# Will this change to a Trainium2 kernel pass its check?

The kernel runs 4 model parts in a row (aimv2, gmlpb, mamba370, rnnt) on the 8 cores of one Trainium2 chip. It is written with Tile and Bass and kept as a source tree under src/, which a build step joins into one file. The check builds it, runs it in the instruction-level simulator with the race detector on, and compares the outputs with a reference. The source before the change passes.

## The change

~~~diff
--- a/src/aimv2/front.py
+++ b/src/aimv2/front.py
@@ -126,5 +126,5 @@
             flips = [lambda sec, n=n, step=step: step(sec, self.s[n][:, 0:FREE], self.cs[n]) for n, step in enumerate(own)]
             self.rounds(SPLIT, ROWS + 2, Filler(flips))
 SPLIT = 8
-LAG = 3
+LAG = 2
 
--- a/src/common/stream.py
+++ b/src/common/stream.py
@@ -11,15 +11,22 @@
         self.count, self.gate = 0, None
     def hold(self, gate):
         self.gate = gate
-    def load(self, tile, *pairs):
+    def load(self, tile, *pairs, flight=None):
         env, sync, sem = self.env, self.env.nc.sync, self.sems[self.count % RING]
         with env.tc.tile_critical(name=f"load{self.count}", done={(sem, 16 * len(pairs)): [tile]}):
             if self.gate is not None:
                 sync.wait_ge(self.gate.sem, 1)
-            for out, in_ in pairs:
+            for n, (out, in_) in enumerate(pairs):
+                if flight and n >= flight:
+                    sync.wait_ge(sem, 16 * (n + 1 - flight))
                 sync.dma_start(out=out, in_=in_).then_inc(sem, 16)
         self.count, self.gate = self.count + 1, None
         return tile
+FLIGHT = 3
+def pieces(out, src, n):
+    k = out.shape[1]
+    edges = [k * i // n for i in range(n + 1)]
+    return [(out[:, lo:hi], src[:, lo:hi]) for lo, hi in zip(edges, edges[1:])]
 def tiles(ap, p=128):
     return ap.rearrange("(k p) m -> p k m", p=p)
 
--- a/src/gmlpb/weights.py
+++ b/src/gmlpb/weights.py
@@ -1,7 +1,7 @@
 from src.common import tokens
 from src.common.env import ALU, AXIS_X, BF16, F32
 from src.common.pe import flips, product
-from src.common.stream import tiles
+from src.common.stream import FLIGHT, pieces, tiles
 from src.common.vectors import Columns, rows_of
 from src.gmlpb.config import DIM, FT, HALF, K, OWN, TOKENS, U, WIDE
 TILES = TOKENS // 128
@@ -17,7 +17,7 @@
     src = tiles(env.ins["gmlpb_w_in0"][:])
     if name == "out":
         w = env.keep("g.wout", [OWN, U, DIM], BF16)
-        env.stream.load(w, (w[:], tiles(env.ins["gmlpb_w_out0"][:], OWN)))
+        env.stream.load(w, *pieces(w[:], tiles(env.ins["gmlpb_w_out0"][:], OWN), 4), flight=FLIGHT)
     else:
         lo = {"side": HALF, "main": 0}[name]
         w = env.keep("g.w" + name, [128, K, HALF], BF16)
--- a/src/mamba370/weights.py
+++ b/src/mamba370/weights.py
@@ -1,7 +1,7 @@
 from concourse import bass
 from src.common.env import ACT, ALU, BF16, F32
 from src.common.pe import matmul
-from src.common.stream import tiles
+from src.common.stream import FLIGHT, pieces, tiles
 from src.common.vectors import Columns, rows_of
 from src.mamba370.config import DIM, KJ, KO, OWN_HEADS, T, TAPS, UT, VAL, VT
 FOLDED = (("m.wu", "m.wue", UT * 128), ("m.wz", "m.wze", VAL), ("m.wdt", "m.wdte", OWN_HEADS))
@@ -38,7 +38,8 @@
 def load_out(env, half):
     n = KO // 2
     w = env.tile(f"m.wo{half}", [128, n, DIM], BF16)
-    env.stream.load(w, (w[:], tiles(env.ins["mamba370_w_o"][128 * n * half : 128 * n * (half + 1)])))
+    src = tiles(env.ins["mamba370_w_o"][128 * n * half : 128 * n * (half + 1)])
+    env.stream.load(w, *pieces(w[:], src, 8 if half else 1), flight=FLIGHT)
     env.kept.setdefault("m.wo", []).append(w)
 def diagonals(env):
     vec, table, ident = env["m.vec"], env["m.cols"], env["c.ident"]
--- a/src/rnnt/weights.py
+++ b/src/rnnt/weights.py
@@ -1,6 +1,6 @@
 from src.common.env import BF16
 from src.common.pe import flips
-from src.common.stream import tiles
+from src.common.stream import FLIGHT, pieces, tiles
 from src.common.vectors import Columns, rows_of
 from src.rnnt.config import DIM, GATES, K, SEQS, U, UP
 BIAS = {"b_in": (0, GATES), "b_mup": (GATES, UP), "b_mdown": (GATES + UP, DIM), "b_o": (GATES + UP + DIM, DIM)}
@@ -23,5 +23,5 @@
     shapes = {"w_in": ("r.win", K, GATES), "w_back": ("r.wback", K, GATES), "w_o": ("r.wo", K, DIM), "w_mup": ("r.wup", K, UP), "w_mdown": ("r.wdown", U, DIM)}
     key, k, m = shapes[name]
     t = env.keep(key, [128, k, m], BF16)
-    env.stream.load(t, (t[:], tiles(env.ins["rnnt_" + name][:])))
+    env.stream.load(t, *pieces(t[:], tiles(env.ins["rnnt_" + name][:]), 8 if k > K else 4), flight=2 if name in ("w_mup", "w_mdown") else FLIGHT)
 
--- a/src/schedule.py
+++ b/src/schedule.py
@@ -34,9 +34,9 @@
     norms.constants(env)
     consts.upper(env, 512)
     embed.columns(env)
-    loads.rows(env, 0, 4)
+    loads.rows(env, 0, 3)
     loads.qkv(env)
-    loads.rows(env, 4, 10)
+    loads.rows(env, 3, 10)
     loads.wo(env)
     loads.gate_up(env, 0, 0)
     loads.gate_up(env, 0, 1)
~~~

## Review

The diff adds a wait on the load's own semaphore between pieces in Stream.load of src/common/stream.py, and the semaphore comes from self.sems[self.count % RING]. This read asks what RING is, how the semaphores are made, and whether their counts are cleared between two loads that share one.

~~~text
$ cat -n src/common/stream.py | sed -n '1,60p'
1	RING = 12
2	class Gate:
3	    def __init__(self, env, name):
4	        self.sem = env.tc.alloc_semaphore(f"gate_{name}")
5	    def open(self, sec, engine):
6	        sec.engine(engine).nop().then_inc(self.sem, 1)
7	class Stream:
8	    def __init__(self, env):
9	        self.env = env
10	        self.sems = [env.tc.alloc_semaphore(f"load{n}") for n in range(RING)]
11	        self.count, self.gate = 0, None
12	    def hold(self, gate):
13	        self.gate = gate
14	    def load(self, tile, *pairs):
15	        env, sync, sem = self.env, self.env.nc.sync, self.sems[self.count % RING]
16	        with env.tc.tile_critical(name=f"load{self.count}", done={(sem, 16 * len(pairs)): [tile]}):
17	            if self.gate is not None:
18	                sync.wait_ge(self.gate.sem, 1)
19	            for out, in_ in pairs:
20	                sync.dma_start(out=out, in_=in_).then_inc(sem, 16)
21	        self.count, self.gate = self.count + 1, None
22	        return tile
23	def tiles(ap, p=128):
24	    return ap.rearrange("(k p) m -> p k m", p=p)
~~~

RING is 12, and lines 1 to 24 show no clear of a load semaphore, so a thirteenth load takes the semaphore of the first. The new inner wait uses the absolute count 16 * (n + 1 - flight). This search asks where tile_critical and its done argument are defined in the library, to learn whether that count starts at zero on reuse.

~~~text
$ grep -rnE 'tile_critical|done_sem|def .*\bdone\b' lib/concourse
(library or docs, not printed)
~~~

The search pointed to lib/concourse/tile_rust.pyi, where tile_critical is declared at line 849. This read asks what done means there: whether each section's semaphore count starts at zero, and what a wait on that same semaphore inside the section may do.

~~~text
$ cat -n lib/concourse/tile_rust.pyi | sed -n '846,925p'
(library or docs, not printed)
~~~

The stub at lines 849 to 855 gives only the type of done, so the base count on reuse and the legality of an inner wait stay open. This search asks which pages of docs/ state the rules for done, for semaphores in a critical section, and for several DMA increments on one semaphore.

~~~text
$ grep -rnE 'done=|done`|several DMAs|DMAs? .*(same|one) semaphore|partial(ly)? .*(wait|semaphore|count)|semaphore race|in flight|outstanding' docs
(library or docs, not printed)
~~~

The search pointed to docs/trainium-docs/programming-models/02-tile.md lines 118 to 172 and docs/trainium-docs/engines/05-dma-engines.md line 152. Hazards now named: an inner count met by another DMA's increments, a stale count on semaphore reuse, the sync queue blocking, and the row reordering. This read asks how a wait inside a done section counts and when the section's engines hold.

~~~text
$ cat -n docs/trainium-docs/programming-models/02-tile.md | sed -n '116,176p'
(library or docs, not printed)
~~~

The search also pointed to docs/trainium-docs/engines/05-dma-engines.md line 152, which treats two DMAs on one semaphore. This read asks what increments a DMA makes one by one, whether waits between overlapping DMAs count as a fault, and whether DMAs on one queue land in order.

~~~text
$ cat -n docs/trainium-docs/engines/05-dma-engines.md | sed -n '138,176p'
(library or docs, not printed)
~~~

Page 02-tile.md lines 147, 157 and 174 show that, until the context closes, the counts of a semaphore listed in done, the body's constant wait_ge included, are rebased to the section's entry, and that increments, except those from other cores, wait for the previous section's count. Page 05-dma-engines.md line 152 says that while a second DMA on the same semaphore is in flight, the count due to the first can be reached before all of the first one's data is there. This search asks how the race detector treats such a middle wait.

~~~text
$ grep -rnE '[Ss]emaphore race|sem_race|SemaphoreRace|semaphore_race|ambiguous (wait|semaphore)|racy (wait|inc)|race_detect.*sem|wait.*(could|can|may) be (met|satisfied)' lib/concourse
(library or docs, not printed)
~~~

The search gave the name SemaphoreRace, among others at lib/concourse/race_detector.pyi line 42 and race_detector.py line 11, but no rule, so the rule is still open. This read asks what race_detector.pyi states around that line about a wait value and the several DMA increments that might meet it.

~~~text
$ cat -n lib/concourse/race_detector.pyi | sed -n '1,80p'
(library or docs, not printed)
~~~

The stub's lines 1 to 80 give SemaphoreRace no rule, so how a middle wait is treated stays open. This search asks which documentation lines state what the simulator's race detector does with a wait on a semaphore that several DMAs of one queue increment.

~~~text
$ grep -rnE '([Rr]ace detector|[Dd]etector|[Ss]imulator).{0,160}(semaphore|increment|same queue|one queue|wait)|increments?.{0,120}(unordered|not ordered|in order|any order)|One semaphore per' docs
(library or docs, not printed)
~~~

Line 152 of 05-dma-engines.md stays the nearest text; no listed line states the detector's rule, so that hazard stays open and weighed by line 152. This search turns to the other hunks: where is LAG used, where does loads.rows live, who takes a held gate, and where in src/ is a load semaphore waited on?

~~~text
$ grep -rnE '\bLAG\b|def rows\(|loads\.rows|\.hold\(|stream\.load\(|\.wait_ge\(|stream\.sems|load_out\(' src
src/aimv2/front.py:86:                if i == LAG - 1:
src/aimv2/front.py:88:                if i >= LAG:
src/aimv2/front.py:89:                    self.embed(i - LAG, keys, queries, values)
src/aimv2/front.py:90:            for i in range(ROWS - LAG, ROWS - 2):
src/aimv2/front.py:129:LAG = 3
src/aimv2/weights.py:8:def rows(env, first, last):
src/aimv2/weights.py:12:        env.stream.load(xs[i], (xs[i][:], env.ins["aimv2_x"][128 * i : 128 * (i + 1), :]))
src/aimv2/weights.py:15:    env.stream.load(w, *((w[:, n], env.ins["aimv2_w_" + name][:].rearrange("(p k) m -> p k m", k=K)) for n, name in ((1, "k"), (0, "q"), (2, "v"))))
src/aimv2/weights.py:18:    env.stream.load(w, (w[:], tiles(env.ins["aimv2_w_o"][:])))
src/aimv2/weights.py:22:    env.stream.load(t, (t[:], tiles(env.ins["aimv2_w_" + name][:, lo:hi])))
src/aimv2/weights.py:27:    env.stream.load(w, (w[:], tiles(env.ins["aimv2_w_down"][:])[:, lo:hi]))
src/aimv2/back.py:95:def rows(env, which, first, last, bank):
src/schedule.py:37:    loads.rows(env, 0, 4)
src/schedule.py:39:    loads.rows(env, 4, 10)
src/schedule.py:64:    env.stream.hold(arrived)
src/schedule.py:82:    mamba_weights.load_out(env, 0)
src/schedule.py:97:    env.stream.hold(arrived)
src/schedule.py:118:    env.stream.hold(arrived)
src/schedule.py:119:    mamba_weights.load_out(env, 1)
src/schedule.py:126:    env.stream.hold(arrived)
src/common/section.py:60:            self.eng[e].wait_ge(self.sem[other], count)
src/common/stream.py:18:                sync.wait_ge(self.gate.sem, 1)
src/gmlpb/weights.py:20:        env.stream.load(w, (w[:], tiles(env.ins["gmlpb_w_out0"][:], OWN)))
src/gmlpb/weights.py:24:        env.stream.load(w, (w[:], src[:, :, lo : lo + HALF]))
src/gmlpb/weights.py:28:    env.stream.load(raw, (raw[:], tiles(w[:])))
src/gmlpb/outer.py:39:def rows(env):
src/mamba370/leave.py:38:    def rows(sec, half):
src/mamba370/weights.py:33:    env.stream.load(wu, (wu[:, :, 0:VAL], own), (wu[:, :, VAL:], tiles(ins["mamba370_w_u"][:, 2048:2304])))
src/mamba370/weights.py:36:        env.stream.load(w, (w[:], tiles(ins["mamba370_" + name][:])))
src/mamba370/weights.py:38:def load_out(env, half):
src/mamba370/weights.py:41:    env.stream.load(w, (w[:], tiles(env.ins["mamba370_w_o"][128 * n * half : 128 * n * (half + 1)])))
src/rnnt/weights.py:26:    env.stream.load(t, (t[:], tiles(env.ins["rnnt_" + name][:])))
~~~

The search showed LAG at lines 86, 88, 89, 90 and 129 of src/aimv2/front.py, and in src/ no wait on a load semaphore inside Stream.load, which waits only on a gate at line 18. This read asks which rows the loop touches with LAG at 2 and what it waits on before each embed.

~~~text
$ cat -n src/aimv2/front.py | sed -n '52,129p'
52	    def evacuate(self, which, g, ps, cps, e):
53	        at, n = FREE * g, WIDTHS[g]
54	        ps = ps[:, 0:n]
55	        if which == 2:
56	            self.copy(e, [cps], [self.cv[g]], self.v[:, 4 * g : 4 * g + n // 128, :], ps.rearrange("p (b e) -> p b e", e=128))
57	        elif which == 1:
58	            self.copy(e, [cps], [self.ck[g]], self.k[:, at : at + n], ps)
59	        elif e == "act":
60	            self.sec.do(e, [cps], [self.cq[g]], "mul", out=self.q[:, at : at + n], in_=ps, mul=SCALE)
61	        else:
62	            self.sec.do(e, [cps], [self.cq[g]], "tensor_scalar", out=self.q[:, at : at + n], in0=ps, scalar1=SCALE, scalar2=None, op0=ALU.mult)
63	    def group(self, which, g, ps, cps, e):
64	        for i in range(4 * g, 4 * g + WIDTHS[g] // 128):
65	            self.project(which, i, ps, cps)
66	        self.evacuate(which, g, ps, cps, e)
67	    def thirds(self):
68	        third = lambda n, g: self.s[n][:, FREE * g : FREE * (g + 1)]
69	        keys = [(third(0, 0), self.cs[0]), (third(0, 1), self.cs[0]), (third(0, 2), self.cs2[0])]
70	        return keys, (third(1, 0), self.cs[1]), [(third(1, 1), self.cs[1]), (third(1, 2), self.cs2[1]), (third(1, 0), self.cs[1])]
71	    def emit_embed(self):
72	        with Section(self.env, "embed") as self.sec:
73	            self.cells(self.sec)
74	            keys, queries, values = self.thirds()
75	            self.warm()
76	            for i in range(3):
77	                self.square(i)
78	            self.scale(0)
79	            for i in range(ROWS):
80	                if i + 1 < ROWS:
81	                    self.scale(i + 1)
82	                self.flip(i)
83	                if i + 3 < ROWS:
84	                    self.square(i + 3)
85	                self.keep(i)
86	                if i == LAG - 1:
87	                    self.fold()
88	                if i >= LAG:
89	                    self.embed(i - LAG, keys, queries, values)
90	            for i in range(ROWS - LAG, ROWS - 2):
91	                self.embed(i, keys, queries, values)
92	            for i in (ROWS - 2, ROWS - 1):
93	                self.project(1, i, *keys[2])
94	            for g, e in enumerate(("act", "dve", "act")):
95	                self.evacuate(1, g, *keys[g], e)
96	    def embed(self, i, keys, queries, values):
97	        self.project(1, i, *keys[i // 4])
98	        if i < 4:
99	            self.project(0, i, *queries)
100	        self.project(2, i, *values[i // 4])
101	        if i == 3:
102	            self.evacuate(0, 0, *queries, "act")
103	            self.evacuate(2, 0, *values[0], "dve")
104	    def emit(self, filler):
105	        with Section(self.env, "front") as self.sec:
106	            self.cells(self.sec)
107	            _, _, values = self.thirds()
108	            self.scores(0)
109	            self.evacuate(2, 1, *values[1], "act")
110	            for i in (ROWS - 2, ROWS - 1):
111	                self.project(2, i, *values[2])
112	            self.evacuate(2, 2, *values[2], "act")
113	            self.top(0)
114	            self.scores(1)
115	            self.exp(0)
116	            self.group(0, 1, self.t[1], self.ct[1], "act")
117	            self.top(1)
118	            self.exp(1)
119	            self.divide(0)
120	            self.scores(2)
121	            self.group(0, 2, self.t[0], self.ct[0], "dve")
122	            self.rounds(0, SPLIT, filler)
123	    def emit_rest(self, own):
124	        with Section(self.env, "front2") as self.sec:
125	            Attend.cells(self, self.sec)
126	            flips = [lambda sec, n=n, step=step: step(sec, self.s[n][:, 0:FREE], self.cs[n]) for n, step in enumerate(own)]
127	            self.rounds(SPLIT, ROWS + 2, Filler(flips))
128	SPLIT = 8
129	LAG = 3
~~~

Lines 79 to 91 of front.py show that LAG at 2 issues the same embeds, all but the last one loop step earlier; loop waits were not shown there. Still open: the row split, whose body in src/aimv2/weights.py was not read, and the detector. This search asks what lib/concourse comments say of the detector and several DMA increments on one semaphore.

~~~text
$ grep -rnE '([Rr]ace detector|detector).{0,120}(sem|inc|DMA|wait|count)|(intermediate|partial|middle) (count|value|wait)|(share|sharing|shared) (one|a) semaphore|(DMAs|increments).{0,60}(any order|out of order|in flight).{0,60}(sem|count|wait)' lib/concourse
(library or docs, not printed)
~~~

The last search showed no line that states the detector's rule for middle waits; that rule stays unread. Bodies of loads.rows and fold are also unread. Which result does the check give for the changed kernel?

## Verdict

1. The change cuts several loads into pieces on one semaphore and puts waits between them in Stream.load. It also sets LAG to 2 and moves one row load behind qkv.
2. Before, stream.py lines 17 to 20 waited only on the gate; Tile's readers waited for the full count, 16 * len(pairs), which only all pieces together can reach.
3. Reuse after RING = 12 loads: 02-tile.md lines 147 and 157 rebase the body's wait_ge to the entry count and hold increments for the previous section. A stale count is closed by these lines.
4. Blocking: each new wait needs 16 * (n + 1 - flight), from n pieces already issued ahead on sync. It ends, so no cycle comes from it.
5. LAG: front.py lines 79 to 91 issue the same embeds, all but the last one loop step earlier. The bodies of fold, flip and loads.rows (aimv2/weights.py line 8) were not read, so this part stays open; a failure there is less likely.
6. The heaviest risk: at n = 3 with flight 3, the wait is for 16 while three DMAs, each adding 16, are in flight. 05-dma-engines.md line 152 says such a count can be filled by a later DMA's early completions. With flight 2 the wait for 16 has two candidates. No line orders these increments before the wait.
7. The detector's rule was not read. It likely reports this wait as one that different increments can meet.

Forecast: semaphore race.

## The check

~~~text
tile_stack_aimv2_gmlpb_mamba370_rnnt.py: 41 modules, 1906 lines
E   concourse.bass_interp.WorkerRaceCondition: Worker process crashed during simulation: 1 (exit code 1), 2 (exit code 1), 3 (exit code 1), 4 (exit code 1), 5 (exit code 1), 6 (exit code 1), 7 (exit code 1), 8 (exit code 1)
E   Worker 1 raised bass_rust.SemaphoreRace: SP (I-3155) waits for semaphore $112 load11 >= 48, which can be met by SP (I-3151) (incremented it to 48) and also by SP (I-3153) (incremented it to 80): on hardware the wait may pass after either.
E   (The other workers' errors are in this exception's `raised`, and on stderr.)
1 failed
~~~

## Finding the cause

The result settled the open detector question: SP (I-3155) waits for load11 >= 48, which I-3151 (to 48) and I-3153 (to 80) can both meet. This search asks which other places in src/ read the stream's count or sems or RING, or allocate semaphores, since a cure may give each flight slot a semaphore.

~~~text
$ grep -rnE 'stream\.count|\.sems\b|\bRING\b|alloc_semaphore|Stream\(|flight|FLIGHT|\.count\b' src
src/schedule.py:28:        env.stream = Stream(env)
src/common/section.py:13:        self.eng, self.sem, self.count = {}, {}, {}
src/common/section.py:22:                self.env.lanes[key] = self.env.tc.alloc_semaphore(f"steps_{e}{self.lane}")
src/common/section.py:23:            self.sem[e], self.count[e] = self.env.lanes[key], 0
src/common/section.py:37:                self.done.setdefault((self.sem[e], self.count[e]), [])
src/common/section.py:74:        self.count[e] += 1
src/common/section.py:76:            c.readers[e] = self.count[e]
src/common/section.py:78:            c.wrote, c.readers = (e, self.count[e]), {}
src/common/stream.py:1:RING = 12
src/common/stream.py:4:        self.sem = env.tc.alloc_semaphore(f"gate_{name}")
src/common/stream.py:10:        self.sems = [env.tc.alloc_semaphore(f"load{n}") for n in range(RING)]
src/common/stream.py:11:        self.count, self.gate = 0, None
src/common/stream.py:14:    def load(self, tile, *pairs, flight=None):
src/common/stream.py:15:        env, sync, sem = self.env, self.env.nc.sync, self.sems[self.count % RING]
src/common/stream.py:16:        with env.tc.tile_critical(name=f"load{self.count}", done={(sem, 16 * len(pairs)): [tile]}):
src/common/stream.py:20:                if flight and n >= flight:
src/common/stream.py:21:                    sync.wait_ge(sem, 16 * (n + 1 - flight))
src/common/stream.py:23:        self.count, self.gate = self.count + 1, None
src/common/stream.py:25:FLIGHT = 3
src/common/exchange.py:14:        (recv,) = self.cc.sems
src/common/exchange.py:29:        cc, (recv,) = self.cc, self.cc.sems
src/gmlpb/weights.py:4:from src.common.stream import FLIGHT, pieces, tiles
src/gmlpb/weights.py:20:        env.stream.load(w, *pieces(w[:], tiles(env.ins["gmlpb_w_out0"][:], OWN), 4), flight=FLIGHT)
src/mamba370/weights.py:4:from src.common.stream import FLIGHT, pieces, tiles
src/mamba370/weights.py:42:    env.stream.load(w, *pieces(w[:], src, 8 if half else 1), flight=FLIGHT)
src/rnnt/weights.py:3:from src.common.stream import FLIGHT, pieces, tiles
src/rnnt/weights.py:26:    env.stream.load(t, *pieces(t[:], tiles(env.ins["rnnt_" + name][:]), 8 if k > K else 4), flight=2 if name in ("w_mup", "w_mdown") else FLIGHT)
~~~

The race names load11, the twelfth semaphore of the ring. This read asks for the load order in src/schedule.py.

~~~text
$ cat -n src/schedule.py | sed -n '28,107p'
28	        env.stream = Stream(env)
29	        layers(env)
30	def layers(env):
31	    env.nc.scalar.preload_act_table_set("natural_log_exp_and_others")
32	    consts.identity(env)
33	    consts.ones(env)
34	    norms.constants(env)
35	    consts.upper(env, 512)
36	    embed.columns(env)
37	    loads.rows(env, 0, 3)
38	    loads.qkv(env)
39	    loads.rows(env, 3, 10)
40	    loads.wo(env)
41	    loads.gate_up(env, 0, 0)
42	    loads.gate_up(env, 0, 1)
43	    embed.own_rows(env)
44	    permute = gmlpb_weights.load_positions(env)
45	    loads.gate_up(env, 1, 0)
46	    own = embed.own_steps(env)
47	    loads.gate_up(env, 1, 1)
48	    vectors = gmlpb_weights.vectors(env)
49	    loads.gate_up(env, 2, 0)
50	    loads.gate_up(env, 2, 1)
51	    attention = front.Front(env)
52	    attention.emit_embed()
53	    heads = embed.exchange(env, 0)
54	    attention.emit(Filler(permute))
55	    heads.send(env["a.mix0"][:])
56	    heads = embed.exchange(env, 1)
57	    attention.emit_rest(own)
58	    loads.gate_up(env, 3, 0)
59	    loads.gate_up(env, 3, 1)
60	    heads.send(env["a.mix1"][:])
61	    env.whole_banks()
62	    arrived = Gate(env, "heads")
63	    back.project(env, arrived, [env["a.vec"].step])
64	    env.stream.hold(arrived)
65	    for c in (4, 5):
66	        loads.gate_up(env, c, 0)
67	        loads.gate_up(env, c, 1)
68	    mamba_weights.vectors(env)
69	    for n in range(4):
70	        loads.down(env, n)
71	    side = inner.exchange(env)
72	    sums = gmlpb_weights.sums(env)
73	    first = Filler(vectors, gmlpb_weights.positions(env), sums[:2])
74	    back.hidden(env, env["a.chunks"], 0, 12, first)
75	    mamba_weights.load(env)
76	    taps, shift = mamba_weights.diagonals(env), gmlpb_weights.shift(env)
77	    second = Filler(sums[2:], [env["m.vec"].step], taps[:6], shift[:1], taps[6:10], shift[1:2], taps[10:14], shift[2:], taps[14:])
78	    back.hidden(env, env["a.chunks"], 12, 22, second)
79	    folds = Filler(mamba_weights.fold(env))
80	    for name in ("side", "main"):
81	        gmlpb_weights.load(env, name)
82	    mamba_weights.load_out(env, 0)
83	    back.down(env, 0, 2, folds)
84	    back.down(env, 2, 4, Filler())
85	    back.rows(env, 0, 0, 4, 0)
86	    inner.norm(env)
87	    back.down(env, 4, 6, Filler())
88	    inner.flip(env)
89	    back.down(env, 6, 8, Filler())
90	    inner.side(env)
91	    side.send(env["g.sent"][:].rearrange("p (s f) -> p s f", s=8))
92	    mixed = outer.exchange(env, 0)
93	    inner.main_half(env)
94	    run_steps(env, "small", folds.rest() + mamba_weights.small(env), 18)
95	    arrived = Gate(env, "side")
96	    outer.mix(env, 0, arrived)
97	    env.stream.hold(arrived)
98	    gmlpb_weights.load(env, "out")
99	    mixed.send(env["g.mixed0"][:])
100	    mixed = outer.exchange(env, 1)
101	    outer.mix(env, 1)
102	    mixed.send(env["g.mixed1"][:])
103	    rows = enter.exchange(env)
104	    run_steps(env, "gain", mamba_weights.gain(env, 0), 9)
105	    back.rows(env, 0, 4, 8, 0)
106	    back.rows(env, 1, 0, 8, 1)
107	    outer.project(env)
~~~

The body of loads.rows in src/aimv2/weights.py was left unread before the run, and the split moved from 4 to 3. This read asks whether its tiles depend on the values of first and last.

~~~text
$ cat -n src/aimv2/weights.py | sed -n '1,30p'
1	from src.aimv2.config import DIM, HID, K
2	from src.common.env import BF16
3	from src.common.stream import tiles
4	WIDE = 512
5	CHUNKS = -(-HID * 128 // WIDE)
6	DOWN = 4
7	EDGES = [round(HID * n / DOWN) for n in range(DOWN + 1)]
8	def rows(env, first, last):
9	    xs = env.kept.setdefault("a.x", [])
10	    for i in range(first, last):
11	        xs.append(env.tile("a.x", [128, DIM], BF16))
12	        env.stream.load(xs[i], (xs[i][:], env.ins["aimv2_x"][128 * i : 128 * (i + 1), :]))
13	def qkv(env):
14	    w = env.keep("a.wqkv", [128, 3, K, 128], BF16)
15	    env.stream.load(w, *((w[:, n], env.ins["aimv2_w_" + name][:].rearrange("(p k) m -> p k m", k=K)) for n, name in ((1, "k"), (0, "q"), (2, "v"))))
16	def wo(env):
17	    w = env.keep("a.wo", [128, K, DIM], BF16)
18	    env.stream.load(w, (w[:], tiles(env.ins["aimv2_w_o"][:])))
19	def gate_up(env, c, which):
20	    name, lo, hi = ("gate", "up")[which], WIDE * c, min(WIDE * (c + 1), HID * 128)
21	    t = env.tile(f"a.w{name}{c}", [128, K, hi - lo], BF16)
22	    env.stream.load(t, (t[:], tiles(env.ins["aimv2_w_" + name][:, lo:hi])))
23	    env.kept.setdefault("a.chunks", {})[c, which] = t
24	def down(env, n):
25	    lo, hi = EDGES[n], EDGES[n + 1]
26	    w = env.tile(f"a.wdown{n}", [128, hi - lo, DIM], BF16)
27	    env.stream.load(w, (w[:], tiles(env.ins["aimv2_w_down"][:])[:, lo:hi]))
28	    env.kept.setdefault("a.wdown", []).append((w, lo, hi))
~~~

The definitions of fold, flip and warm in src/aimv2/front.py were also left open before the run. This read asks which tiles they use at LAG 2 and whether any order there rests on LAG being 3.

~~~text
$ cat -n src/aimv2/front.py | sed -n '1,51p'
1	from src.aimv2.attend import Attend
2	from src.aimv2.config import DIM, FREE, K, ROWS, SCALE, TOKENS, WIDTHS
3	from src.common.env import ACT, ALU, BF16, F32
4	from src.common.filler import Filler
5	from src.common.norms import rstd_column
6	from src.common.pe import flips, matmul, product
7	from src.common.section import Section
8	WARM = 40
9	class Front(Attend):
10	    def __init__(self, env):
11	        super().__init__(env)
12	        self.h = env.keep("a.h", [128, K, TOKENS], BF16)
13	        self.w, self.x = env["a.wqkv"], env["a.x"]
14	        self.xn = [env.tile("a.xn", [128, DIM], BF16) for _ in range(3)]
15	        self.junk = env.tile("a.junk", [128, DIM], BF16)
16	        self.ss = env.tile("a.ss1", [128, ROWS], F32)
17	        self.rstd = env.tile("a.rstd1", [128, ROWS], F32)
18	    def cells(self, sec):
19	        super().cells(sec)
20	        c = sec.part
21	        self.cx = [c(x) for x in self.x]
22	        self.cxn = [c(t) for t in self.xn]
23	        self.cjunk = c(self.junk)
24	        self.css, self.crstd = [c(self.ss) for _ in range(ROWS)], [c(self.rstd) for _ in range(ROWS)]
25	        self.ch = [c(self.h) for _ in range(ROWS)]
26	        self.cws = sec.parts(self.w, K)
27	    def warm(self):
28	        ones, ps = self.env["c.ones"], self.t[1][:, 0:128]
29	        self.sec.pe([self.sec.cell(ones)], [self.ct[1]], [matmul(ps, ones[:], ones[:], True, True) for _ in range(WARM)])
30	    def square(self, i):
31	        ss, rstd = self.ss[:, i : i + 1], self.rstd[:, i : i + 1]
32	        self.sec.do("act", [self.cx[i]], [self.cjunk, self.css[i]], "activation", out=self.junk[:], in_=self.x[i][:], func=ACT.Square, scale=1.0 / 32, accum_out=ss)
33	        rstd_column(self.env, self.sec, rstd, ss, self.css[i], self.crstd[i])
34	    def scale(self, i):
35	        self.sec.do("dve", [self.cx[i], self.crstd[i]], [self.cxn[i % 3]], "tensor_scalar",
36	                    out=self.xn[i % 3][:], in0=self.x[i][:], scalar1=self.rstd[:, i : i + 1], scalar2=None, op0=ALU.mult)
37	    def flip(self, i):
38	        xn, tr = self.xn[i % 3], self.t[i % 2][:].bitcast(BF16).rearrange("p (k t) -> p k t", k=K)
39	        self.sec.pe([self.cxn[i % 3], self.cid], [self.ct[i % 2]], flips([tr[:, k, :] for k in range(K)], [xn[:, k::K] for k in range(K)], self.env["c.ident"][:]))
40	    def keep(self, i):
41	        tr = self.t[i % 2][:].bitcast(BF16).rearrange("p (k t) -> p k t", k=K)
42	        self.sec.do("dve", [self.ct[i % 2]], [self.ch[i]], "tensor_copy", out=self.h[:, :, 128 * i : 128 * (i + 1)], in_=tr)
43	    def fold(self):
44	        g = self.env["a.ga"]
45	        for k in range(K):
46	            self.sec.do("dve", [self.sec.cell(g)], [self.cws[k]], "tensor_scalar", out=self.w[:, :, k, :], in0=self.w[:, :, k, :], scalar1=g[:, k : k + 1], scalar2=None, op0=ALU.mult)
47	    def project(self, which, i, ps, cps):
48	        b = i % 4
49	        out, h, w = ps[:, 128 * b : 128 * (b + 1)], self.h[:, :, 128 * i : 128 * (i + 1)], self.w[:, which]
50	        pairs = [(h[:, k, :], w[:, k, :]) if which == 2 else (w[:, k, :], h[:, k, :]) for k in range(K)]
51	        self.sec.pe([*self.cws, self.ch[i]], [cps], product(out, pairs))
~~~

These reads showed that each row load appends its own tile whatever the split, and that fold scales all of a.wqkv before the first embed at LAG 2 as at 3. RING and the stream's own sems appear in stream.py alone; the sems in src/common/exchange.py are those of self.cc. Does one ring semaphore per flight slot cure the race that SP (I-3155) reported on load11?

SemaphoreRace names the SP wait load11 >= 48, met by I-3151 (to 48) and also by I-3153 (to 80). In src/common/stream.py line 21 the change waits for 16 * (n + 1 - flight) on the one semaphore that line 22 lets every piece increment. The counts fit an entry count of 32 and flight 3: pieces 0, 1 and 2 raise it to 48, 64 and 80, and before piece 3 the wait is 32 + 16 = 48. Several DMAs are in flight there, so a later piece's increments can fill the count before piece 0 has landed. The old load had no wait between pairs, and its readers waited for the total. Lines 20 and 21 of the change set it off.

~~~diff
--- a/src/common/stream.py
+++ b/src/common/stream.py
@@ -12,15 +12,18 @@
     def hold(self, gate):
         self.gate = gate
     def load(self, tile, *pairs, flight=None):
-        env, sync, sem = self.env, self.env.nc.sync, self.sems[self.count % RING]
-        with env.tc.tile_critical(name=f"load{self.count}", done={(sem, 16 * len(pairs)): [tile]}):
+        env, sync, slots = self.env, self.env.nc.sync, min(flight or 1, len(pairs))
+        sems = [self.sems[(self.count + n) % RING] for n in range(slots)]
+        done = {(sem, 16 * len(pairs[n::slots])): [tile] for n, sem in enumerate(sems)}
+        with env.tc.tile_critical(name=f"load{self.count}", done=done):
             if self.gate is not None:
                 sync.wait_ge(self.gate.sem, 1)
             for n, (out, in_) in enumerate(pairs):
-                if flight and n >= flight:
-                    sync.wait_ge(sem, 16 * (n + 1 - flight))
+                sem = sems[n % slots]
+                if flight and n >= slots:
+                    sync.wait_ge(sem, 16 * (n // slots))
                 sync.dma_start(out=out, in_=in_).then_inc(sem, 16)
-        self.count, self.gate = self.count + 1, None
+        self.count, self.gate = self.count + slots, None
         return tile
 FLIGHT = 3
 def pieces(out, src, n):
~~~

The check likely passes. Where flight is given, each slot's semaphore then has one DMA in flight, so a wait for 16 * (n // slots) can be met by that slot's last piece and no later one. The tile is listed under each slot's total, so its readers wait for all pieces.

~~~text
tile_stack_aimv2_gmlpb_mamba370_rnnt.py: 41 modules, 1909 lines
Relative error of output 0 in the simulator: 3.250e-03
Relative error of output 1 in the simulator: 5.164e-03
Relative error of output 2 in the simulator: 6.909e-03
Relative error of output 3 in the simulator: 8.131e-03
1 passed
~~~

The fix was run again with one part left out at a time (lines of the changed kernel):
- src/common/stream.py:15: needed; without it: E   NameError: name 'sems' is not defined
- src/common/stream.py:20: needed; without it: E   NameError: name 'sem' is not defined
- src/common/stream.py:23: not needed, the check passes without it.

What is left of the fix, which passes:

~~~diff
--- a/src/common/stream.py
+++ b/src/common/stream.py
@@ -12,13 +12,16 @@
     def hold(self, gate):
         self.gate = gate
     def load(self, tile, *pairs, flight=None):
-        env, sync, sem = self.env, self.env.nc.sync, self.sems[self.count % RING]
-        with env.tc.tile_critical(name=f"load{self.count}", done={(sem, 16 * len(pairs)): [tile]}):
+        env, sync, slots = self.env, self.env.nc.sync, min(flight or 1, len(pairs))
+        sems = [self.sems[(self.count + n) % RING] for n in range(slots)]
+        done = {(sem, 16 * len(pairs[n::slots])): [tile] for n, sem in enumerate(sems)}
+        with env.tc.tile_critical(name=f"load{self.count}", done=done):
             if self.gate is not None:
                 sync.wait_ge(self.gate.sem, 1)
             for n, (out, in_) in enumerate(pairs):
-                if flight and n >= flight:
-                    sync.wait_ge(sem, 16 * (n + 1 - flight))
+                sem = sems[n % slots]
+                if flight and n >= slots:
+                    sync.wait_ge(sem, 16 * (n // slots))
                 sync.dma_start(out=out, in_=in_).then_inc(sem, 16)
         self.count, self.gate = self.count + 1, None
         return tile
~~~

## Why

In src/common/stream.py the changed Stream.load let every piece of a load increment one semaphore and, where flight was given, from piece n = flight on first waited for 16 * (n + 1 - flight). More than one of the pieces already issued could fill that count: the check raised SemaphoreRace, since SP (I-3155) waits for load11 >= 48, which I-3151 (to 48) and I-3153 (to 80) can both meet. With one semaphore per flight slot the check passed, while LAG = 2 and the row split stayed in place. The runs do not name the tile of that load, nor show whether the loads with flight=2 would fail alone. On a load semaphore, a wait for part of what a load's already issued DMAs would add to that semaphore failed; waits for the whole of it held.

Read before the verdict: src/common/stream.py:1-60, lib/concourse/tile_rust.pyi:846-925, docs/trainium-docs/programming-models/02-tile.md:116-176, docs/trainium-docs/engines/05-dma-engines.md:138-176, lib/concourse/race_detector.pyi:1-80, src/aimv2/front.py:52-129.
